# Will this change to a Trainium2 kernel pass its check?

The kernel runs 3 model parts in a row (llama1b, internvit, internlm) on the 8 cores of one Trainium2 chip. It is written with Tile and Bass and kept as a source tree under src/, which a build step joins into one file. The check builds it, runs it in the instruction-level simulator with the race detector on, and compares the outputs with a reference. The source before the change passes.

## The change

~~~diff
--- a/src/common/consts.py
+++ b/src/common/consts.py
@@ -18,9 +18,8 @@
     pool.mark(nc.gpsimd.memset(a.pick[:], 0.0))
     pool.settle()
     for place, value in ((a.kT[64:128], 0.0), (a.kT[64:65], 1.0), (a.qT[64:128], 0.0)):
-        e.at["pads"] = pool.mark(nc.gpsimd.memset(place, value))
+        e.at["pads"] = e.at["fills"] = pool.mark(nc.gpsimd.memset(place, value))
         pool.settle()
-    e.at["fills"] = pool.mark(nc.gpsimd.memset(a.own[:], 0.0))
 def bias_rows(e):
     nc, a, pool = e.nc, e.arena, e.pool
     e.at["half"] = pool.mark(nc.gpsimd.memset(a.half[:], -0.5))
--- a/src/common/env.py
+++ b/src/common/env.py
@@ -2,7 +2,7 @@
 from src.common.banks import Banks
 from src.common.exchange import Exchange
 from src.common.lanes import Gate, Lane
-from src.common.places import SLOTS
+from src.common.places import NOW
 from src.common.stream import Stream
 class Env:
     def __init__(self, tc, ins, outs):
@@ -14,7 +14,7 @@
         self.gates, self.at = [], {}
         self.arena = Arena(nc)
         self.banks = Banks(nc)
-        self.stream = Stream(self, self.arena.slots, SLOTS)
+        self.stream = Stream(self, self.arena.slots, NOW)
         self.exchange = Exchange(self)
     def gate(self, name, tensors):
         g = Gate(self.tc, name, tensors)
--- a/src/common/places.py
+++ b/src/common/places.py
@@ -1,9 +1,11 @@
 from math import prod
 from src.common.names import BF, F32
 SLOT, SLOTS = 8192, 12
+NOW = 10
 TOP = SLOT * SLOTS
 LATE = (TOP + 96448, TOP + 104640, TOP + 22048)
 PLAN = {
+    "hX": (SLOT * NOW, [128, 8, 768], BF),
     "ident": (TOP, [128, 128], BF),
     "mask": (TOP + 256, [128, 128], BF),
     "pick": (TOP + 512, [128, 208], BF),
@@ -34,6 +36,8 @@
     "hTA": (TOP + 22048, [128, 8, 768], BF),
     "silu": (TOP + 34336, [128, 2, 384], F32),
     "pT": (TOP + 37408, [128, 2, 6, 4, 128], BF),
+    "xnX": (TOP + 49696, [128, 2048], BF),
+    "hsX": (TOP + 53792, [128, 16, 3, 16], BF),
     "part": (TOP + 49696, [128, 3, 2048], BF),
     "recvA": (TOP + 61984, [128, 3, 2048], BF),
     "recvB": (TOP + 74272, [128, 3, 2048], BF),
--- a/src/common/stream.py
+++ b/src/common/stream.py
@@ -1,4 +1,4 @@
-SHARING = 29
+SHARING = 26
 class Stream:
     def __init__(self, e, tensors, now):
         self.e, self.tensors, self.gates = e, tensors, {}
--- a/src/common/vectors.py
+++ b/src/common/vectors.py
@@ -22,10 +22,10 @@
         e.at[name] = gate.raise_by(16)
 def load_biases(e):
     rows = e.arena.vecrows
-    e.act.wait(e.at["fills"])
+    e.sp.wait(e.at["fills"])
     gate = e.gate("biases", [rows])
     for name, (at, n) in BIASES.items():
-        e.nc.scalar.dma_start(out=rows[at : at + n, :], in_=e.ins[name][:].rearrange("(k p) -> k p", p=128)).then_inc(gate.sem, 16)
+        e.nc.sync.dma_start(out=rows[at : at + n, :], in_=e.ins[name][:].rearrange("(k p) -> k p", p=128)).then_inc(gate.sem, 16)
         e.at["bias_rows"] = gate.raise_by(16)
 def turn_biases(e):
     a, b = e.arena, e.banks.next(e.pe)
--- a/src/llama/config.py
+++ b/src/llama/config.py
@@ -1,4 +1,5 @@
 from src.common.config import Attention
 TILES, WIDTH = 6, 2048
+ROWS = (slice(0, 48), slice(64, 112))
 ATTENTION = Attention("1", 4, TILES, True, "adaa", q="qT", k="kT", v="v", p="pT", mix="mix", mixT="mixT", small="small", reads=1024, inv=16)
 
--- a/src/llama/front.py
+++ b/src/llama/front.py
@@ -3,7 +3,9 @@
 from src.common.names import AF
 from src.common.norm import inv_sqrt
 from src.common.turn import scaled, turn
+from src.llama import own
 from src.llama.config import TILES, WIDTH
+DIRECT = 3
 def factors(e, t):
     nc, a, act = e.nc, e.arena, e.act
     x, ss = e.stream.tensor(("x", t))[:, 0:WIDTH], a.small[:, t : t + 1]
@@ -30,25 +32,32 @@
 def project(e, t):
     queries(e, t)
     keys_values(e, t)
+def tokens(e, t, k):
+    if t < DIRECT:
+        return e.arena.xT[:, t % 2, k, :], e.at["xT", t, k // 8]
+    return own.turned(e, t, k), e.at["hX", "got"]
 def queries(e, t):
-    a, pe = e.arena, e.pe
+    pe = e.pe
     b, wq = e.banks.next(pe), view(e.stream.tensor("w_q"), [16, 256])
     for k in range(16):
-        pe.wait(e.at["xT", t, k // 8], e.stream.mark["w_q", k // 8])
-        e.nc.tensor.matmul(out=b.f[:, 0:256], lhsT=a.xT[:, t % 2, k, :], rhs=wq[:, k, :], start=k == 0, stop=k == 15)
+        x, ready = tokens(e, t, k)
+        pe.wait(ready, e.stream.mark["w_q", k // 8])
+        e.nc.tensor.matmul(out=b.f[:, 0:256], lhsT=x, rhs=wq[:, k, :], start=k == 0, stop=k == 15)
     e.at["q", t] = b
 def keys_values(e, t):
     nc, a, pe, act = e.nc, e.arena, e.pe, e.act
     b, wkv = e.at["q", t], view(e.stream.tensor("w_kv"), [2, 16, 64])
     pe.wait(e.stream.mark["w_kv"])
     for k in range(16):
-        ins = nc.tensor.matmul(out=b.f[:, 256:384], lhsT=a.xT[:, t % 2, k, :], rhs=wkv[:, :, k, :], start=k == 0, stop=k == 15)
+        ins = nc.tensor.matmul(out=b.f[:, 256:384], lhsT=tokens(e, t, k)[0], rhs=wkv[:, :, k, :], start=k == 0, stop=k == 15)
     e.at["qkv", t] = pe.mark(ins)
     if t == TILES - 1:
         e.stream.release("w_q", e.at["qkv", t])
         e.stream.release("w_kv", e.at["qkv", t])
-    act.wait(e.at["qkv", t], e.at["rs", t], e.at.get(("turned", t - 2)))
-    rs = a.small[:, 8 + t : 9 + t]
+        for slot in (10, 11):
+            e.stream.join(slot, e.at["qkv", t])
+    act.wait(e.at["qkv", t], e.at.get(("rs", t)), e.at.get(("turned", t - 2)))
+    rs = a.small[:, 8 + t : 9 + t] if t < DIRECT else 1.0
     e.at["qk", t] = act.mark(nc.scalar.activation(out=a.qk[:, t % 2], in_=b.f[:, 0:320], func=AF.Copy, scale=rs))
     b.free = e.at["v", t] = act.mark(nc.scalar.activation(out=a.v[:, t, 0, 0:64], in_=b.f[:, 320:384], func=AF.Copy, scale=rs))
 
--- a/src/llama/middle.py
+++ b/src/llama/middle.py
@@ -1,27 +1,18 @@
-from concourse import bass
 from src.common import rows, vectors
 from src.common.names import AF, AXIS, OP
 from src.common.norm import inv_sqrt, over_rms
 from src.common.turn import columns, scaled
-from src.llama.config import TILES, WIDTH
-ROWS = (slice(0, 48), slice(64, 112))
-def own(e, pid):
-    nc, a = e.nc, e.arena
-    gate = e.gate("own", [a.own])
+from src.llama.config import ROWS, WIDTH
+def clear(e):
     e.pool.wait(e.at["pick"], e.at["fills"])
     e.pool.settle()
-    e.at["x1_zero"] = e.pool.mark(nc.gpsimd.memset(a.x1[32:64, :], 0.0))
+    e.at["x1_zero"] = e.pool.mark(e.nc.gpsimd.memset(e.arena.x1[32:64, :], 0.0))
     e.pool.settle()
-    e.sp.wait(e.at["fills"])
-    for t in range(TILES):
-        r = rows.first_row(t)
-        nc.sync.dma_start(out=a.own[r : r + 16, :], in_=e.ins["llama1b_x"][bass.ds(pid * 16 + 128 * t, 16), :]).then_inc(gate.sem, 16)
-        e.at["own"] = gate.raise_by(16)
 def residual(e, half):
     nc, a, act, dve = e.nc, e.arena, e.act, e.dve
     rw, recv = ROWS[half], a.recvB if half else a.recvA
     e.pe.wait(e.at["pick"])
-    dve.wait(e.at["own"], e.at["pick"], e.at["x1_zero"])
+    dve.wait(e.at["own", half], e.at["pick"], e.at["x1_zero"])
     sq = a.small[rw, 40:44]
     cols = [slice(512 * q, 512 * q + 512) for q in range(4)]
     for q0 in (0, 2):
--- /dev/null
+++ b/src/llama/own.py
@@ -0,0 +1,34 @@
+from concourse import bass
+from src.common import vectors
+from src.common.names import AF, OP
+from src.common.norm import inv_sqrt, over_rms
+from src.common.rows import first_row
+from src.common.turn import columns
+from src.llama.config import ROWS, WIDTH
+def load(e, lane, pid, half):
+    a = e.arena
+    gate = e.gate(f"own{half}", [a.own])
+    for t in range(3 * half, 3 * half + 3):
+        r = first_row(t)
+        lane.eng.dma_start(out=a.own[r : r + 16, :], in_=e.ins["llama1b_x"][bass.ds(pid * 16 + 128 * t, 16), :]).then_inc(gate.sem, 16)
+        e.at["own", half] = gate.raise_by(16)
+def norm(e, _=0):
+    nc, a, act, rw = e.nc, e.arena, e.act, ROWS[1]
+    ss, rs = a.small[rw, 46:47], a.small[rw, 47:48]
+    act.wait(e.at["own", 1])
+    squared = act.mark(nc.scalar.activation(out=a.xnX[rw, :], in_=a.own[rw, :], func=AF.Square, accum_out=ss))
+    e.at["normedX"] = over_rms(e, a.own, a.xnX, rs, rw, 0, inv_sqrt(e, rs, ss, 1.0 / WIDTH, squared, rw))
+def spread(e, _=0):
+    nc, a, dve, g = e.nc, e.arena, e.dve, vectors.gain(e, "llama1b_g_a")
+    dve.wait(e.at["llama1b_g_a"])
+    def evacuate(b, k0, turned):
+        dve.wait(turned)
+        src = b.b[:].rearrange("p (k n) -> p k n", k=8)[:, :, 0:48].rearrange("p k (s i) -> p k s i", i=16)
+        gain = g[:, k0 : k0 + 8].unsqueeze(2).unsqueeze(3).broadcast_to([128, 8, 3, 16])
+        out = a.hsX[:, :, :, k0 : k0 + 8].rearrange("p i s k -> p k s i")
+        return dve.mark(nc.vector.tensor_tensor(out=out, in0=src, in1=gain, op=OP.mult))
+    last = columns(e, a.xnX, ROWS[1], 16, e.at["normedX"], evacuate)
+    e.exchange.send("hX", a.hX[:], a.hsX[:].rearrange("p i s k -> p (i s k)"), [a.hX, a.hsX], [last], repeat="R p f -> S p R f")
+def turned(e, t, k):
+    return e.arena.hX[:].rearrange("p r (i m) -> p (r i) m", i=16)[:, :, 16 * (t - 3) + k]
+
--- a/src/llama/plan.py
+++ b/src/llama/plan.py
@@ -1,4 +1,5 @@
 from src.common.stream import blocks, features, view
+FIRST = 5
 def loads(ins):
     w = lambda name: ins["llama1b_w_" + name]
     x = lambda t: (("x", t), lambda s: [(s[:, 0:2048], ins["llama1b_x"][128 * t : 128 * t + 128, :])])
@@ -7,7 +8,7 @@
         ("w_q", lambda s: [(view(s, [16, 256])[:, 8 * i : 8 * i + 8], features(w("q")[:, :], 16)[:, 8 * i : 8 * i + 8]) for i in range(2)]),
         x(1),
         ("w_kv", lambda s: [(view(s, [16, 64], 1024 * i), features(w(c)[:, :], 16)) for i, c in enumerate("kv")]),
-        *(x(t) for t in range(2, 6)),
+        x(2),
         ("w_o", lambda s: [(view(s, [2, 2048]), blocks(w("o")[:, :]))]),
     ]
     for j in range(0, 8, 2):
--- a/src/llama/rotary.py
+++ b/src/llama/rotary.py
@@ -1,10 +1,12 @@
 from src.common.names import OP
 from src.common.turn import turn
-def load(e, t):
-    gate = e.gate(f"trig{t}", [e.arena.trig])
+def load(e, lo, hi):
+    gate = e.gate(f"trig{lo}", [e.arena.trig])
     for i, name in enumerate(("cos", "sin")):
-        e.nc.scalar.dma_start(out=e.arena.trig[:, i, t], in_=e.ins["llama1b_" + name][128 * t : 128 * t + 128, :]).then_inc(gate.sem, 16)
-        e.at["trig", t] = gate.raise_by(16)
+        src = e.ins["llama1b_" + name][128 * lo : 128 * hi, :].rearrange("(t p) n -> p t n", p=128)
+        e.nc.sync.dma_start(out=e.arena.trig[:, i, lo:hi], in_=src).then_inc(gate.sem, 16)
+        done = gate.raise_by(16)
+    e.at.update({("trig", t): done for t in range(lo, hi)})
 def products(e, t):
     nc, a, dve, pool = e.nc, e.arena, e.dve, e.pool
     qk, ra, rb = a.qk[:, t % 2], a.rot_a, a.rot_b
--- a/src/llama/tail.py
+++ b/src/llama/tail.py
@@ -2,7 +2,7 @@
 from src.common.stream import view
 from src.common.matmul import share
 from src.common.names import OP
-from src.llama.middle import ROWS
+from src.llama.config import ROWS
 PIECE_PLACE = (("partL", 0), ("partL", 1), ("partR", 0), ("partR", 1), ("partL", 2), ("partL", 0), ("partL", 1))
 PIECE_SEND = ("r0", "r0", "r2", "r2", "r4", "r5", "r5")
 LEFT_SENDS = ((0, 2), (2, 4), (4, 5))
--- a/src/orders.py
+++ b/src/orders.py
@@ -1,6 +1,6 @@
 ATTENTION1 = """
-    f0 F0 q0 f1 F1 k0 R0 Q1 h0 H0 R1 F2 f2 F3 f3 S0 h1 Q2 D0 H1 F4 f4 M0 R2 Q3 h2 H2 S1 S2 D1 T0 M1 Q4 R3 D2 h3 H3 V0 M2 T1 X0 S3 D3 V1
-    T2 R4 W0 X1 V2 W1 X2 F5 f5 W2 h4 q5 H4 M3 k5 S4 R5 D4 T3 h5 V3 H5 M4 X3 A0 E0 w3 W3 B0 T4 S5 D5 V4 M5 X4 T5 W4 V5 X5 W5"""
+    F0 N0 q0 P0 f0 F1 k0 f1 R0 Q1 h0 H0 R1 F2 f2 S0 h1 Q2 D0 H1 M0 R2 S1 D1 T0 Q3 h2 H2 S2 M1 Q4 R3 D2 h3 H3 V0 M2 T1 X0 S3 D3 V1
+    T2 R4 W0 X1 V2 W1 X2 W2 h4 q5 H4 M3 k5 S4 R5 D4 T3 h5 V3 H5 M4 X3 A0 E0 w3 W3 B0 T4 S5 D5 V4 M5 X4 T5 W4 V5 X5 W5"""
 HIDDEN = "G0 G1 G2 A1 E1 G3 g4 B1 u4 G5 G6 G7 I0 I1 I2 I3 I4 I5 I6 I7"
 HAND_OVER = "L1 L2 L3 L4 L5 a0 n0 R0 p0 r2 a1 n1 r3 r4 p1 b0"
 LAYER2 = "r5 Q0 R3 Q1 v0 S0 D0 S1 S2"
--- a/src/schedule.py
+++ b/src/schedule.py
@@ -6,19 +6,17 @@
 from src.common.sections import section
 from src.internlm import plan as lm_plan
 from src.internvit import plan as iv_plan
-from src.llama import plan, rotary
-FIRST_LOADS = 13
+from src.llama import own, plan, rotary
 def start(e):
     loads = [*plan.loads(e.ins), *iv_plan.loads(e.ins), *lm_plan.loads(e.ins)]
-    e.stream.want(*loads[:FIRST_LOADS])
+    e.stream.want(*loads[: plan.FIRST])
+    rotary.load(e, 0, 3)
     vectors.load_gains(e, ["llama1b_g_a"], e.nc.scalar)
+    own.load(e, e.act, e.nc.scalar.partition_id(), 1)
     warm.start(e, 12)
-    rotary.load(e, 0)
     e.nc.scalar.preload_act_table_set(steps.EXP)
-    rotary.load(e, 1)
     consts.fill(e)
-    rotary.load(e, 2)
-    return loads[FIRST_LOADS:]
+    return loads[plan.FIRST :]
 def in_flight(*parts):
     return [way + part for way in ("got_", "sent_") for part in parts]
 def run(tc, ins, outs):
@@ -27,14 +25,14 @@
     e.y = rank0.buffers(nc, BF)
     queues = {mybir.EngineType.SP, mybir.EngineType.Activation}
     with tc.manual_schedule(engines=queues):
-        with section(e, "main", ["load32", "load33", "load34"]):
+        with section(e, "main", ["load29", "load30", "load31"]):
             held = start(e)
             pid = nc.sync.partition_id()
             steps.run_early(e, orders.ATTENTION1 + " " + orders.HIDDEN, pid, held)
             steps.run_late(e, orders.HAND_OVER)
             steps.run_late(e, orders.LAYER2)
         rank0.store(e, nc.sync, pid, "y0", (1, 6))
-        with section(e, "layer2", ["load36", *in_flight("y1a", "y1b")]):
+        with section(e, "layer2", ["load33", *in_flight("y1a", "y1b")]):
             steps.run_late(e, orders.LAYER2B)
         rank0.store(e, nc.sync, pid, "y0", (0, 6), rank0.RIGHT)
         rank0.store(e, nc.sync, pid, "y0", (0, 1))
--- a/src/steps.py
+++ b/src/steps.py
@@ -11,9 +11,9 @@
 from src.internvit import project as iv_project
 from src.internvit import tail as iv_tail
 from src.internvit import up as iv_up
-from src.llama import attention, front, hidden, middle, rotary, tail
+from src.llama import attention, front, hidden, middle, own, rotary, tail
 EARLY = {
-    "F": front.columns, "f": front.factors, "Q": front.project, "q": front.queries, "k": front.keys_values, "R": rotary.products,
+    "N": own.norm, "P": own.spread, "F": front.columns, "f": front.factors, "Q": front.project, "q": front.queries, "k": front.keys_values, "R": rotary.products,
     "h": rotary.sums, "H": rotary.heads, "S": attention.scores, "D": attention.maxima,
     "M": attention.max_rows, "T": attention.weights, "V": attention.values, "X": attention.columns, "W": attention.output,
     "A": middle.residual, "E": middle.scale, "B": middle.spread, "G": lambda e, j: hidden.run(e, 0, j), "I": lambda e, j: hidden.run(e, 1, j),
@@ -27,26 +27,31 @@
     "b": rank0.part, "w": warm.keep, "y": lm_front.norm, "z": lm_front.spread, "K": lm_up.run, "J": lm_down.run, "O": lm_tail.run,
 }
 EXP, GELU, SILU = "natural_log_exp_and_others", "gelu_apprx_tanh_and_others", "silu_and_others"
+def more(e, held, n, mark):
+    e.sp.wait(mark)
+    e.stream.want(*held[:n])
+    del held[:n]
 def after_early(e, step, pid, held):
-    if step == "F0":
-        for t in (3, 4, 5):
-            rotary.load(e, t)
-    elif step == "k0":
+    if step == "k0":
         consts.picker(e)
-    elif step == "F3":
+    elif step == "F2":
+        rotary.load(e, 3, 6)
         vectors.load_biases(e)
         vectors.load_gains(e, [n for n in vectors.GAINS if n != "llama1b_g_a"], e.nc.sync)
+        more(e, held, 3, e.at["hX", "got"])
     elif step == "Q2":
         consts.bias_rows(e)
     elif step == "W0":
-        middle.own(e, pid)
+        middle.clear(e)
+        own.load(e, e.sp, pid, 0)
         vectors.turn_biases(e)
-    if step == "B0":
+    elif step == "A0":
+        more(e, held, 2, e.at["o2", "got"])
+    elif step == "B0":
         attention.send(e, 3)
-    if step in ("B0", "B1"):
-        now = held[:4] if step == "B0" else held[4:]
-        e.sp.wait(e.at["h" + step[1], "got"])
-        e.stream.want(*now)
+        more(e, held, 4, e.at["h0", "got"])
+    elif step == "B1":
+        more(e, held, len(held), e.at["h1", "got"])
     elif step == "W5":
         through = [lane.last() for lane in (e.pe, e.act, e.dve, e.pool)]
         e.stream.join(12, *through)
~~~

## Review

The diff puts hX, xnX and hsX into PLAN and starts the stream with ten slots. The first question is which tiles of PLAN lie on the bytes of hX at SLOT * 10, of xnX at TOP + 49696 and of hsX at TOP + 53792.

~~~text
$ cat -n src/common/places.py | sed -n '1,80p'
1	from math import prod
2	from src.common.names import BF, F32
3	SLOT, SLOTS = 8192, 12
4	TOP = SLOT * SLOTS
5	LATE = (TOP + 96448, TOP + 104640, TOP + 22048)
6	PLAN = {
7	    "ident": (TOP, [128, 128], BF),
8	    "mask": (TOP + 256, [128, 128], BF),
9	    "pick": (TOP + 512, [128, 208], BF),
10	    "cols": (TOP + 928, [128, 8], F32),
11	    "gains": (TOP + 960, [128, 80], BF),
12	    "z": (TOP + 1312, [128, 2, 4, 65], BF),
13	    "small": (TOP + 2368, [128, 48], F32),
14	    "eps": (TOP + 2560, [128, 1], F32),
15	    "small2": (TOP + 112832, [128, 64], F32),
16	    "biased": (TOP + 113088, [128, 128], BF),
17	    "bias49": (TOP + 113344, [128, 32], BF),
18	    "half": (TOP + 113408, [128, 1], F32),
19	    "x1": (TOP + 2592, [128, 2048], F32),
20	    "own": (TOP + 10784, [128, 2048], BF),
21	    "y0": (TOP + 10784, [128, 2048], BF),
22	    "xn": (TOP + 14880, [128, 2048], BF),
23	    "junk": (TOP + 14880, [128, 2048], BF),
24	    "xn2": (TOP + 14880, [128, 1024], BF),
25	    "brow": (TOP + 16928, [33, 1024], BF),
26	    "hs": (TOP + 18976, [128, 2, 16, 48], BF),
27	    "vecrows": (TOP + 18976, [128, 128], BF),
28	    "hs2a": (TOP + 18976, [128, 8, 32], BF),
29	    "hs2b": (TOP + 19488, [128, 8, 48], BF),
30	    "hs3a": (TOP + 20256, [128, 8, 16], BF),
31	    "hs3b": (TOP + 20512, [128, 8, 64], BF),
32	    "hs4": (TOP + 21536, [128, 16, 16], BF),
33	    "blank": (TOP + 22048, [128, 512], BF),
34	    "hTA": (TOP + 22048, [128, 8, 768], BF),
35	    "silu": (TOP + 34336, [128, 2, 384], F32),
36	    "pT": (TOP + 37408, [128, 2, 6, 4, 128], BF),
37	    "part": (TOP + 49696, [128, 3, 2048], BF),
38	    "recvA": (TOP + 61984, [128, 3, 2048], BF),
39	    "recvB": (TOP + 74272, [128, 3, 2048], BF),
40	    "xT": (TOP + 86560, [128, 2, 16, 128], BF),
41	    "qkT": (TOP + 94752, [128, 5, 768], BF),
42	    "v": (TOP + 102432, [128, 6, 1, 65], BF),
43	    "qk": (TOP + 103232, [128, 2, 5, 64], F32),
44	    "rot_a": (TOP + 105792, [128, 5, 64], F32),
45	    "rot_b": (TOP + 107072, [128, 5, 64], F32),
46	    "turned": (TOP + 108352, [128, 2, 5, 64], BF),
47	    "trig": (TOP + 109632, [128, 3, 6, 32], BF),
48	    "mix": (TOP + 110784, [128, 2, 4, 64], BF),
49	    "mixT": (TOP + 111808, [128, 2, 2, 128], BF),
50	    "hTB": (TOP + 37408, [128, 8, 768], BF),
51	    "hid": (TOP + 49696, [128, 8, 768], BF),
52	    "partL": (TOP + 61984, [128, 5, 1024], BF),
53	    "recvL": (TOP + 72224, [128, 5, 1024], BF),
54	    "recvR": (TOP + 22048, [128, 7, 1024], BF),
55	    "flat": (TOP + 91680, [128, 1024], BF),
56	    "h2Ta": (TOP + 36384, [128, 8, 256], BF),
57	    "h2Tb": (TOP + 40480, [128, 8, 384], BF),
58	    "v2": (TOP + 46624, [128, 5, 2, 65], BF),
59	    "v2T": (TOP + 47936, [128, 640], BF),
60	    "mix2": (TOP + 47936, [128, 2, 2, 64], BF),
61	    "mix2T": (TOP + 48448, [128, 2, 1, 128], BF),
62	    "q2T": (TOP + 82464, [128, 2, 640], BF),
63	    "k2T": (TOP + 85024, [128, 2, 640], BF),
64	    "p2T": (TOP + 66080, [128, 2, 5, 2, 128], BF),
65	    "part2": (TOP + 36384, [128, 5, 1024], BF),
66	    "recv2": (TOP + 72224, [128, 5, 1024], BF),
67	    "wo2": (TOP + 87584, [128, 1024], BF),
68	    "partR": (TOP + 89632, [128, 2, 1024], BF),
69	    "x1b": (TOP + 87584, [128, 1024], F32),
70	    "h3Ta": (TOP + 93728, [128, 8, 128], BF),
71	    "h3Tb": (TOP + 36384, [128, 8, 512], BF),
72	    "hid2": (TOP + 82464, [128, 4, 640], BF),
73	    "recvM": (TOP + 46624, [128, 1, 1024], BF),
74	    "partM": (TOP + 61984, [128, 5, 1024], BF),
75	    "y1": (TOP + 91680, [128, 1024], BF),
76	    "h4T": (TOP + 49696, [128, 8, 256], BF),
77	    "recv4a": (TOP + 53792, [128, 8, 96], BF),
78	    "recv4b": (TOP + 55328, [128, 8, 96], BF),
79	    "y4": (TOP + 56864, [128, 128], BF),
80	    "part4a": (TOP + 57888, [128, 8, 96], BF),
~~~

PLAN shows part at TOP + 49696, so its first 4096-byte row covers xnX and its second row covers hsX from TOP + 53792. Hazard: a write of part over hsX while the hX exchange still reads it. The step W is attention.output in the diff; what does it wait on before it writes part?

~~~text
$ cat -n src/llama/attention.py | sed -n '1,60p'
1	from src.common import mix, softmax
2	from src.common.stream import view
3	from src.common.rows import BY_ROWS
4	from src.llama.config import ATTENTION as C
5	def scores(e, t):
6	    softmax.scores(e, C, t, [e.at["heads", t], e.at["mask"], e.at["pads"]])
7	def maxima(e, t):
8	    softmax.maxima(e, C, t)
9	def max_rows(e, t):
10	    softmax.max_rows(e, C, t)
11	def weights(e, t):
12	    softmax.weights(e, C, t)
13	def values(e, t):
14	    mix.values(e, C, t)
15	def columns(e, t):
16	    mix.columns(e, C, t)
17	def output(e, t):
18	    a = e.arena
19	    part = a.part[:, t % 3, :]
20	    mix.output(e, C, t, view(e.stream.tensor("w_o"), [2, 2048]), part, [e.stream.mark["w_o"]], [e.at.get((f"o{t - 3}", "sent"))])
21	    if t == C.tiles - 1:
22	        e.stream.release("w_o", e.at["1part", t, "pe"])
23	    if t != 3:
24	        send(e, t)
25	def send(e, t):
26	    a = e.arena
27	    dst = a.recvB if t > 2 else a.recvA
28	    after = [e.at["1part", t, q] for q in range(4)]
29	    e.exchange.send(f"o{t}", dst[:, t % 3 : t % 3 + 1, :], a.part[:, t % 3 : t % 3 + 1, :], [dst, a.part], after, **BY_ROWS)
~~~

From the diff's hunk in src/common/stream.py: what happens to slots 10 and 11 that start outside the stream?

~~~text
$ cat -n src/common/stream.py | sed -n '1,75p'
1	SHARING = 29
2	class Stream:
3	    def __init__(self, e, tensors, now):
4	        self.e, self.tensors, self.gates = e, tensors, {}
5	        self.queue, self.free, self.slot_of, self.mark, self.n = [], [(s, ()) for s in range(now)], {}, {}, 0
6	        self.touched = set()
7	    def want(self, *loads):
8	        self.queue += loads
9	        self.feed()
10	    def feed(self):
11	        e = self.e
12	        while self.queue and self.free:
13	            key, parts = self.queue.pop(0)
14	            s, marks = self.free.pop(0)
15	            self.n += 1
16	            e.sp.wait(*marks)
17	            if self.n > SHARING or s not in self.gates:
18	                self.gates[s] = e.gate(f"load{self.n:02d}", [self.tensors[s]])
19	            gate = self.gates[s]
20	            how = {} if key[0] == "x" or key in ("w_q", "w_kv", "w_o") else dict(max_dma_last_dim=2048)
21	            for i, (out, src) in enumerate(parts(self.tensors[s])):
22	                if i and key == "w_q":
23	                    gate = e.gate(f"load{self.n:02d}b", [self.tensors[s]])
24	                e.nc.sync.dma_start(out=out, in_=src, **how).then_inc(gate.sem, 16)
25	                self.mark[key] = self.mark[key, i] = gate.raise_by(16)
26	            self.slot_of[key] = s
27	            self.touched.add(s)
28	    def tensor(self, key):
29	        self.touched.add(self.slot_of[key])
30	        return self.tensors[self.slot_of[key]]
31	    def release(self, key, *marks):
32	        self.free.append((self.slot_of[key], marks))
33	        self.feed()
34	    def join(self, slot, *marks):
35	        self.free.append((slot, marks))
36	        self.feed()
37	def view(slot, shape, at=0):
38	    n = 1
39	    for s in shape:
40	        n *= s
41	    names = "abcd"[: len(shape)]
42	    return slot[:, at : at + n].rearrange(f"p ({' '.join(names)}) -> p {' '.join(names)}", **dict(zip(names, shape)))
43	def features(w, k):
44	    return w.rearrange("(p k) n -> p k n", k=k)
45	def blocks(w):
46	    return w.rearrange("(k p) n -> p k n", p=128)
~~~

attention.output line 20 passes the load mark of w_o as ready and, as free, only the sent mark of o(t-3), which is absent for t 0 to 2. With the diff's NOW of 10, stream lines 5 and 34 show that slots 10 and 11 first enter free by join. To find out: what exactly does exchange.send mark as sent and got?

~~~text
$ cat -n src/common/exchange.py | sed -n '1,75p'
1	from src.common.names import ALL
2	class Exchange:
3	    def __init__(self, e):
4	        self.e, self.first, self.sent = e, True, []
5	    def send(self, name, out, src, tensors, after, repeat=None, rearrange=None, **sizes):
6	        e = self.e
7	        got, sent = e.gate("got_" + name, tensors[:1]), e.gate("sent_" + name, tensors[1:])
8	        e.pool.wait(*after, *self.sent[:-3])
9	        extra = dict(bir_kernel_barrier=ALL) if self.first else {}
10	        self.first = False
11	        kind = dict(repeat=repeat) if repeat else dict(rearrange=rearrange)
12	        e.nc.gpsimd.remote_dma_broadcast_einops(out, src, remote_sem=got.sem, local_sem=sent.sem, sizes=sizes or None, **kind, **extra)
13	        e.at[name, "got"] = got.raise_by(16)
14	        e.at[name, "sent"] = sent.raise_by(e.nc.gpsimd.remote_dma_broadcast_local_sem_inc)
15	        self.sent.append(e.at[name, "sent"])
16	    def credit(self, name, buffers, after):
17	        e = self.e
18	        gate, said = e.gate("credit_" + name, []), e.gate("said_" + name, [])
19	        e.pool.wait(*after)
20	        word = e.nc.gpsimd.remote_sem_update_broadcast(gate.sem, said.sem, replica_group_size=8, release=buffers)
21	        e.at[name] = gate.raise_by(word.ins.remote_sem_inc())
22	        e.at[name, "sent"] = said.raise_by(word.ins.local_sem_inc())
~~~

From attention.py line 20: which waits does mix.output put before the copies into part?

~~~text
$ cat -n src/common/mix.py | sed -n '1,60p'
1	from src.common.matmul import share
2	from src.common.names import OP
3	from src.common.turn import turn
4	def values(e, c, t, ready=(), free=()):
5	    nc, a, pe, dve = e.nc, e.arena, e.pe, e.dve
6	    p, v, n = getattr(a, c.p), getattr(a, c.v), t + 1 if c.causal else c.tiles
7	    b = e.banks.next(pe)
8	    pe.wait(e.at[c.tag + "exp", t], *ready)
9	    for h in range(c.heads):
10	        for r in range(n):
11	            ins = nc.tensor.matmul(out=b.f[:, 65 * h : 65 * h + 65], lhsT=p[:, t % 2, r, h, :], rhs=v[:, r, h % v.shape[2], :], start=r == 0, stop=r == n - 1)
12	    e.at[c.tag + "values", t] = pe.mark(ins)
13	    o = b.f[:, 0 : 65 * c.heads].rearrange("p (h n) -> p h n", h=c.heads)
14	    at = c.inv + c.heads * (t % 2)
15	    inv = getattr(a, c.small)[:, at : at + c.heads].unsqueeze(2)
16	    dve.wait(e.at[c.tag + "values", t], e.at.get((c.tag + "mix", t - 2)))
17	    dve.wait(dve.mark(nc.vector.reciprocal(out=inv, in_=o[:, :, 64:65])), e.at.get((c.tag + "mixT", t - 2)), *free)
18	    halves, heads = (lambda x: x.rearrange("p (e j) n -> p e j n", e=2)), getattr(a, c.mix)[:, t % 2].rearrange("p (j e) n -> p e j n", e=2)
19	    b.free = e.at[c.tag + "mix", t] = dve.mark(nc.vector.tensor_tensor(out=heads, in0=halves(o[:, :, 0:64]), in1=halves(inv).broadcast_to([128, 2, c.heads // 2, 64]), op=OP.mult))
20	def columns(e, c, t):
21	    a, dve, mix, mixT = e.arena, e.dve, getattr(e.arena, c.mix), getattr(e.arena, c.mixT)
22	    b = e.banks.next(e.pe)
23	    e.pe.wait(e.at[c.tag + "mix", t])
24	    n = c.heads // 2
25	    e.at[c.tag + "mixT", t] = turn(e, b, [mix[:, t % 2, 2 * j : 2 * j + 2, :] for j in range(n)])
26	    dve.wait(e.at[c.tag + "mixT", t], e.at.get((c.tag + "part", t - 2, "pe")))
27	    b.free = e.at[c.tag + "mixed", t] = dve.mark(dve.copy(mixT[:, t % 2], b.b[:, 0 : 128 * n].rearrange("p (j n) -> p j n", j=n)))
28	def output(e, c, t, wo, part, ready=(), free=()):
29	    mixT = getattr(e.arena, c.mixT)
30	    e.pe.wait(e.at[c.tag + "mixed", t], *ready)
31	    for q, lane in enumerate(c.out_lanes):
32	        cols = slice(512 * q, 512 * q + 512)
33	        pairs = [(mixT[:, t % 2, j, :], wo[:, j, cols]) for j in range(c.heads // 2)]
34	        e.at[c.tag + "part", t, "pe"], e.at[c.tag + "part", t, q] = share(e, pairs, part[:, cols], e.act if lane == "a" else e.dve, free)
~~~

From the diff's hunk in src/steps.py: what do the steps do in after_early?

~~~text
$ cat -n src/steps.py | sed -n '1,80p'
1	from src.common import consts, rank0, vectors, warm
2	from src.internlm import down as lm_down
3	from src.internlm import front as lm_front
4	from src.internlm import tail as lm_tail
5	from src.internlm import up as lm_up
6	from src.internvit import attention as iv_attention
7	from src.internvit import down as iv_down
8	from src.internvit import fold as iv_fold
9	from src.internvit import front as iv_front
10	from src.internvit import middle as iv_middle
11	from src.internvit import project as iv_project
12	from src.internvit import tail as iv_tail
13	from src.internvit import up as iv_up
14	from src.llama import attention, front, hidden, middle, rotary, tail
15	EARLY = {
16	    "F": front.columns, "f": front.factors, "Q": front.project, "q": front.queries, "k": front.keys_values, "R": rotary.products,
17	    "h": rotary.sums, "H": rotary.heads, "S": attention.scores, "D": attention.maxima,
18	    "M": attention.max_rows, "T": attention.weights, "V": attention.values, "X": attention.columns, "W": attention.output,
19	    "A": middle.residual, "E": middle.scale, "B": middle.spread, "G": lambda e, j: hidden.run(e, 0, j), "I": lambda e, j: hidden.run(e, 1, j),
20	    "g": lambda e, j: hidden.gate(e, 0, j), "u": lambda e, j: hidden.up(e, 0, j), "w": warm.keep,
21	}
22	LATE = {
23	    "L": tail.left, "a": tail.sum_left, "n": iv_front.norm, "p": iv_front.spread, "R": lambda e, i: (tail.right(e, 2 * i), tail.right(e, 2 * i + 1)), "r": tail.right, "Y": tail.sum_right,
24	    "Q": iv_project.run, "v": iv_project.value_rows, "S": iv_attention.scores, "D": iv_attention.maxima, "M": iv_attention.max_rows,
25	    "T": iv_attention.weights, "V": iv_attention.values, "X": iv_attention.columns, "W": iv_attention.output,
26	    "N": iv_middle.norm, "P": iv_middle.spread, "U": iv_up.run, "G": iv_down.run, "Z": iv_tail.run,
27	    "b": rank0.part, "w": warm.keep, "y": lm_front.norm, "z": lm_front.spread, "K": lm_up.run, "J": lm_down.run, "O": lm_tail.run,
28	}
29	EXP, GELU, SILU = "natural_log_exp_and_others", "gelu_apprx_tanh_and_others", "silu_and_others"
30	def after_early(e, step, pid, held):
31	    if step == "F0":
32	        for t in (3, 4, 5):
33	            rotary.load(e, t)
34	    elif step == "k0":
35	        consts.picker(e)
36	    elif step == "F3":
37	        vectors.load_biases(e)
38	        vectors.load_gains(e, [n for n in vectors.GAINS if n != "llama1b_g_a"], e.nc.sync)
39	    elif step == "Q2":
40	        consts.bias_rows(e)
41	    elif step == "W0":
42	        middle.own(e, pid)
43	        vectors.turn_biases(e)
44	    if step == "B0":
45	        attention.send(e, 3)
46	    if step in ("B0", "B1"):
47	        now = held[:4] if step == "B0" else held[4:]
48	        e.sp.wait(e.at["h" + step[1], "got"])
49	        e.stream.want(*now)
50	    elif step == "W5":
51	        through = [lane.last() for lane in (e.pe, e.act, e.dve, e.pool)]
52	        e.stream.join(12, *through)
53	        e.stream.join(13, *through)
54	    elif step == "I0":
55	        tail.clear(e)
56	        iv_fold.run(e, 0, [e.at["columns", 1]])
57	    elif step == "I4":
58	        iv_fold.run(e, 1, [e.at["fold", 0]])
59	    elif step == "I7":
60	        e.at["hTB free"] = e.pe.last()
61	        e.nc.scalar.preload_act_table_set(EXP)
62	SENDS = {
63	    "L2": lambda e: tail.send_left(e, 0), "L4": lambda e: tail.send_left(e, 1), "L5": lambda e: tail.send_left(e, 2),
64	    "b0": lambda e: tail.send_right(e, 0, 2), "r7": lambda e: tail.send_right(e, 2, 4), "P0": lambda e: tail.send_right(e, 4, 5),
65	    "W0": lambda e: iv_attention.send(e, 0, 1), "W2": lambda e: iv_attention.send(e, 1, 3), "W4": lambda e: iv_attention.send(e, 3, 5),
66	    "G0": lambda e: (iv_down.send(e, 0, 1), tail.send_right(e, 5, 7)), "G2": lambda e: iv_down.send(e, 1, 3), "G4": lambda e: iv_down.send(e, 3, 5),
67	}
68	TABLES = {"N1": GELU, "U3": SILU}
69	def after_late(e, step):
70	    halves = {"R": f"r{2 * int(step[1:]) + 1}"}.get(step[0], step)
71	    if halves in SENDS:
72	        SENDS[halves](e)
73	    if step in TABLES:
74	        e.nc.scalar.preload_act_table_set(TABLES[step])
75	    if step == "r10":
76	        e.exchange.credit("part2 free", [e.arena.h3Tb[:]], [e.at[o, "sent"] for o in ("o20", "o21", "o23")])
77	    if step == "L2":
78	        iv_front.ones(e)
79	        iv_fold.biases(e)
80	    elif step == "p1":
~~~

exchange.py lines 8 and 15 make Pool wait on all but the last three sent marks; line 13 marks got for hX, line 14 sent for hsX. mix.output hands the free list to share. run_early was not shown in these lines. From mix.py line 34: which waits does share put before its copy?

~~~text
$ cat -n src/common/matmul.py | sed -n '1,30p'
1	from src.common.names import AF
2	def chain(e, out, pairs, start=True, stop=True):
3	    last = len(pairs) - 1
4	    for i, (lhsT, rhs, *marks) in enumerate(pairs):
5	        e.pe.wait(*marks)
6	        ins = e.nc.tensor.matmul(out=out, lhsT=lhsT, rhs=rhs, start=start and i == 0, stop=stop and i == last)
7	    return e.pe.mark(ins)
8	def share(e, pairs, dst, lane, free=()):
9	    rows = dst.shape[0]
10	    b = e.banks.next(e.pe)
11	    done = chain(e, b.f[0:rows, 0 : dst.shape[1]], pairs)
12	    lane.wait(done, *free)
13	    b.free = lane.mark(lane.copy(dst, b.f[0:rows, 0 : dst.shape[1]]))
14	    return done, b.free
15	def product(e, gate, up, silu, out, view, free_silu=(), free_out=()):
16	    nc, act, dve = e.nc, e.act, e.dve
17	    (bg, mg), (bu, mu) = gate, up
18	    act.wait(mg, *free_silu)
19	    bg.free = act.mark(nc.scalar.activation(out=silu, in_=bg.f[:, 0:384], func=AF.Silu))
20	    dve.wait(mu, bg.free, *free_out)
21	    bu.free = dve.mark(nc.vector.tensor_mul(out=out, in0=view(bu.f[:, 0:384]), in1=view(silu)))
22	    return bu.free
~~~

share line 12 waits on its own matmuls and on the free list, which is empty of exchange marks for t 0 to 2. Hazard left: the W1 copy over hsX. Also to be weighed: turning with 48 rows at partition 64, gate clears, slots 10 and 11. Does any line of src read a sent mark, the through list of steps.py or the Pool queue so as to cover hsX?

~~~text
$ grep -rnE '"sent"|sent_|\.sent|in_flight|through|def section|remote_dma|\.credit' src
src/llama/tail.py:41:        free = [e.at["l0", "sent"]] if i < 2 else [e.at["fold", 1]]
src/llama/tail.py:43:        free = [e.at["2values", 4]] if i == 4 else [e.at["r0", "sent"]]
src/llama/attention.py:20:    mix.output(e, C, t, view(e.stream.tensor("w_o"), [2, 2048]), part, [e.stream.mark["w_o"]], [e.at.get((f"o{t - 3}", "sent"))])
src/llama/hidden.py:17:    sent = [e.at[f"o{t}", "sent"] for t in (3, 4, 5)]
src/internvit/down.py:9:    free = [e.at["r4", "sent"], e.at["r5", "sent"]] if u else [e.at["2values", 4]]
src/internvit/attention.py:11:    softmax.weights(e, C, u, [e.at["l1", "sent"], e.at["l2", "sent"]])
src/internvit/middle.py:18:            lane.wait(e.at["2part", 4, "pe"], e.at["r2", "sent"])
src/schedule.py:22:def in_flight(*parts):
src/schedule.py:23:    return [way + part for way in ("got_", "sent_") for part in parts]
src/schedule.py:37:        with section(e, "layer2", ["load36", *in_flight("y1a", "y1b")]):
src/schedule.py:43:        with section(e, "layer3", in_flight("y2a", "y2b")):
src/internlm/down.py:25:            lane.wait(ready, e.at["m3", "sent"])
src/common/rank0.py:33:    got, sent = e.gate("got_" + name, [out]), e.gate("sent_" + name, [])
src/common/rank0.py:43:            g.remote_dma(dst(rank), src, got.sem, sent.sem, pid=to.peer_pid, routing_id=to.peer_routing_id, dma_engine_mask=to.peer_dma_mask)
src/common/rank0.py:51:    e.at[name, "got"], e.at[name, "sent"] = got.raise_by(arrivals), sent.raise_by(16 * len(pairs))
src/common/sections.py:4:def section(e, name, in_flight=()):
src/common/sections.py:12:        on_its_own = [g for g in e.gates if g.name.startswith(tuple(in_flight))]
src/common/exchange.py:4:        self.e, self.first, self.sent = e, True, []
src/common/exchange.py:7:        got, sent = e.gate("got_" + name, tensors[:1]), e.gate("sent_" + name, tensors[1:])
src/common/exchange.py:8:        e.pool.wait(*after, *self.sent[:-3])
src/common/exchange.py:12:        e.nc.gpsimd.remote_dma_broadcast_einops(out, src, remote_sem=got.sem, local_sem=sent.sem, sizes=sizes or None, **kind, **extra)
src/common/exchange.py:14:        e.at[name, "sent"] = sent.raise_by(e.nc.gpsimd.remote_dma_broadcast_local_sem_inc)
src/common/exchange.py:15:        self.sent.append(e.at[name, "sent"])
src/common/exchange.py:22:        e.at[name, "sent"] = said.raise_by(word.ins.local_sem_inc())
src/steps.py:51:        through = [lane.last() for lane in (e.pe, e.act, e.dve, e.pool)]
src/steps.py:52:        e.stream.join(12, *through)
src/steps.py:53:        e.stream.join(13, *through)
src/steps.py:76:        e.exchange.credit("part2 free", [e.arena.h3Tb[:]], [e.at[o, "sent"] for o in ("o20", "o21", "o23")])
src/steps.py:86:        e.exchange.credit("hid free", [t[:] for t in (e.arena.h4T, e.arena.recv4a, e.arena.recv4b, e.arena.y4)], [e.at["down"]])
~~~

The sent marks listed in src are those of other sends; hX sent enters the list of exchange.py line 15 and is waited on by Pool only at the fourth send after it. So no share copy waits for it. What do the docs say of source reads and the local semaphore of a remote broadcast?

~~~text
$ grep -rnE 'local_sem|remote_dma_broadcast_einops|source.*(reus|overwrit)|race.detect' docs
(library or docs, not printed)
~~~

The grep over docs did not settle whether a received remote increment orders the local source read. Which lines of collectives.md say when the source bytes may be overwritten?

~~~text
$ grep -rnE 'local_sem|overwrit|reuse|still (being )?read' docs/trainium-docs/collectives.md
(library or docs, not printed)
~~~

collectives.md settles nothing about source bytes. The open point remains whether the got wait of Q3, which stands before W1 in ATTENTION1 of the diff, also covers the reads of hsX. Which library lines describe local_sem as the end of the source reads?

~~~text
$ grep -rnE '(local_sem|remote_sem).*(read|source|send|sent|wait|finish|complete|overwr|all )|(read|source|overwr|complete).*(local_sem)' lib/concourse
(library or docs, not printed)
~~~

The library lines on resets of the DMA descriptor rings do not settle when the source bytes are free; the hazard of hsX stays likely. Still open in the diff's own.py: columns is called with ROWS[1], 48 rows at partition 64. How does turn.columns wait, and which lhsT rows and identity does it use?

~~~text
$ cat -n src/common/turn.py | sed -n '1,50p'
1	from src.common.names import OP
2	def turn(e, bank, pieces, width=128):
3	    for i, piece in enumerate(pieces):
4	        n = piece.shape[0]
5	        at = bank.b[0 : piece.free_size(), width * i : width * i + n]
6	        lo = piece.start_partition()
7	        ins = e.nc.tensor.transpose(out=at, in_=piece, identity=e.arena.ident[lo : lo + n, lo : lo + n])
8	    return e.pe.mark(ins)
9	def columns(e, src, rows, blocks, ready, evacuate):
10	    block = src[:, 0 : 128 * blocks].rearrange("p (f k) -> p k f", k=blocks)
11	    e.pe.wait(*ready)
12	    for k0 in range(0, blocks, 8):
13	        b = e.banks.next(e.pe)
14	        b.free = evacuate(b, k0, turn(e, b, [block[rows, k0 + k, :] for k in range(8)]))
15	    return b.free
16	def scaled(e, out, src, gain, bias=None):
17	    nc, dve = e.nc, e.dve
18	    n = out.shape[2]
19	    wide = lambda v: v.unsqueeze(2).broadcast_to([128, v.shape[1], n])
20	    read = dve.mark(nc.vector.tensor_tensor(out=out, in0=src, in1=wide(gain), op=OP.mult))
21	    if bias is None:
22	        return read, read
23	    dve.wait(read)
24	    return read, dve.mark(nc.vector.tensor_tensor(out=out, in0=out, in1=wide(bias), op=OP.add))
~~~

turn.py lines 4 to 14 answer the question: the identity block follows the source's start partition, and PE waits on the ready marks, so 48 rows at partition 64 are consistent. One strong hazard stands, the W1 copy over hsX. The question for the check: does the detector report that pair?

## Verdict

1. The change adds an hX exchange whose source is hsX, 16*3*16 BF values or 1536 bytes from TOP + 53792 (diff of places.py).
2. part starts at TOP + 49696 (places.py:37) with rows of 2048*2 = 4096 bytes, so row 1 starts at 53792, on hsX. Before the change hsX did not exist, and part needed no wait in its first round.
3. W1 writes part[:, 1]. As free, attention.py:20 gives only the sent mark of o(t-3), absent for t = 1. mix.py:34 passes it to share, and matmul.py:12 waits on the matmuls and that empty entry.
4. hX sent is marked in exchange.py:14. Line 8 makes Pool wait on all but the last three sends, so the first such wait stands before the fourth send after hX, behind W1. The grep over src shows no other wait on it.
5. Q3 waits on hX got. That is the gate passed as remote_sem (exchange.py:12), not the sent one. The detector likely does not count got as an order, but this was not read.
6. xnX under part row 0 is read by PE transposes (turn.py:7), and PE runs W0 later: closed.
7. turn.py:4-7 handles partition 64: closed. Slots 10 and 11 join only after qkv 5 (diff; stream.py:16): closed. Load gate names, the sp queue and the unfilled own rows were not traced to the end and stay open, judged lighter.

Forecast: data race.

## The check

~~~text
tile_stack_llama1b_internvit_internlm.py: 51 modules, 1528 lines
E   concourse.bass_interp.WorkerRaceCondition: Worker process crashed during simulation: 1 (exit code 1), 2 (exit code 1), 3 (exit code 1), 4 (exit code 1), 5 (exit code 1), 6 (exit code 1), 7 (exit code 1), 8 (exit code 1)
E   Worker 1 raised bass_rust.RaceCondition: Single-core race (core 0)
E   WRITE(timed_kernel/part_142) without proper synchronization with prior op READ(timed_kernel/hsX_141) that updates sent_hX to 16, but this WRITE only waited on sent_hX >= 0. The prior op reads the source of core 0's remote-DMA group 0: 2 of 8 directions arrived; core 0 semaphore 115: arrival value 2, this WRITE is ordered after 16; core 6 semaphore 115: arrival value 4, this WRITE is ordered after 0 (semaphore values counted in increments since the start of the program).
E   Prior Instruction I-326 :  PL RemoteDMABroadcastHostgenTriggerAnt out=[dt.bfloat16@timed_kernel/hX_109_set:[[6144, 128], [1, 6144]]] in=[dt.bfloat16@timed_kernel/hsX_141_set:[[768, 128], [1, 768]]] contiguous_bytes=1536 remote_sem=115 remote_sem_name=got_hX local_sem_update=SyncUpdate(sync_type='semaphore', id=116, ant_name='sent_hX', update_mode='sem-add-imm', update_value=16, update_reg=None) src_stride_d=0 src_stride_i=262144 src_stride_j=0 dst_stride_s=1536 dst_stride_i=262144 dst_stride_j=0 dim_i=128 dim_j=1 dst_shared=False cce=0 cce_dtype=0 replica_group_size=8 port_peer_only=False  layer=timed_kernel
E   Current Instruction I-859 : ACT TensorCopy wait:S[pe]>=48 out=[dt.bfloat16@timed_kernel/part_142_set+2048:[[6144, 128], [1, 512]]] in=[dt.float32@banks_set+3584:[[4096, 128], [1, 512]]]  update:S[act]++1 layer=timed_kernel
E   Prior READ AP: PhysicalAccessPattern(ap=[[768, 128], [1, 768]], offset=0, dtype=dt.bfloat16, dynamic_ap_info=None, memref='timed_kernel/hsX_141', memsetref='timed_kernel/hsX_141_set', shape_register=None, bass_ap=None)
E   Current WRITE AP: PhysicalAccessPattern(ap=[[6144, 128], [1, 512]], offset=2048, dtype=dt.bfloat16, dynamic_ap_info=None, memref='timed_kernel/part_142', memsetref='timed_kernel/part_142_set', shape_register=None, bass_ap=None)
E   Shadow view of prior READ:185
E   Shadow view of current WRITE:567
E   Prior Instruction Traceback:
E     File "test_sim_stack_llama1b_internvit_internlm.py", line 1161, in test_tile_stack_llama1b_internvit_internlm
E       _rtest()
E     File "test_sim_stack_llama1b_internvit_internlm.py", line 867, in test_tile_stack_llama1b_internvit_internlm
E       _ret = tile_stack_llama1b_internvit_internlm_kernel(tc, ins, outs)
E     File "src/main.py:6, in tile_stack_llama1b_internvit_internlm_kernel
E       schedule__run(tc, ins, outs)
E     File "src/schedule.py:31, in schedule__run
E       steps__run_early(e, orders__ATTENTION1 + " " + orders__HIDDEN, pid, held)
E     File "src/steps.py:100, in steps__run_early
E       steps__EARLY[step[0]](e, int(step[1]))
E     File "src/llama/own.py:31, in llama_own__spread
E       e.exchange.send("hX", a.hX[:], a.hsX[:].rearrange("p i s k -> p (i s k)"), [a.hX, a.hsX], [last], repeat="R p f -> S p R f")
E     File "src/common/exchange.py:12, in send
E       e.nc.gpsimd.remote_dma_broadcast_einops(out, src, remote_sem=got.sem, local_sem=sent.sem, sizes=sizes or None, **kind, **extra)
E     File "concourse/bass.py", line 830, in remote_dma_broadcast_einops
E   Current Instruction Traceback:
E     File "test_sim_stack_llama1b_internvit_internlm.py", line 1161, in test_tile_stack_llama1b_internvit_internlm
E       _rtest()
E     File "test_sim_stack_llama1b_internvit_internlm.py", line 867, in test_tile_stack_llama1b_internvit_internlm
E       _ret = tile_stack_llama1b_internvit_internlm_kernel(tc, ins, outs)
E     File "src/main.py:6, in tile_stack_llama1b_internvit_internlm_kernel
E       schedule__run(tc, ins, outs)
E     File "src/schedule.py:31, in schedule__run
E       steps__run_early(e, orders__ATTENTION1 + " " + orders__HIDDEN, pid, held)
E     File "src/steps.py:100, in steps__run_early
E       steps__EARLY[step[0]](e, int(step[1]))
E     File "src/llama/attention.py:20, in llama_attention__output
E       common_mix__output(e, llama_config__ATTENTION, t, common_stream__view(e.stream.tensor("w_o"), [2, 2048]), part, [e.stream.mark["w_o"]], [e.at.get((f"o{t - 3}", "sent"))])
E     File "src/common/mix.py:34, in common_mix__output
...
E     File "src/common/lanes.py:18, in copy
E       return (self.eng.copy if self.name == "act" else self.eng.tensor_copy)(out=out, in_=in_)
E   caused by RuntimeError: in instruction I-859: OpDebugInfo(OpDebugInfoData { op_name: None, tensorizer_id: None, filename: Some("tile_stack_llama1b_internvit_internlm.py"), lineno: Some(196), bass_funcname: Some("common_lanes__Lane.copy"), kernel_name: Some("test_tile_stack_llama1b_internvit_internlm:timed_kernel"), 
E   (The other workers' errors are in this exception's `raised`, and on stderr.)
1 failed
~~~

## Finding the cause

The run answered that the detector reports the W1 copy over hsX: part offset 2048, ordered only after sent_hX >= 0, and the got_hX wait did not cover it. The question for this run: does the copy pass once it waits for hX sent, and does another hazard follow?

The message names a READ of hsX by the hX broadcast (own.py:31), which raises sent_hX to 16, and an ACT copy that WRITES part at element offset 2048, which waited on sent_hX >= 0. places.py in the diff puts hsX at TOP + 53792, which is part (TOP + 49696) plus one row of 2048 * 2 = 4096 bytes, so the write is part row 1 in step W1. attention.py:20 passes as free the mark (o(t-3), sent), which is absent for t = 1, and matmul.py:12 therefore waits on PE alone. For got_hX (semaphore 115) the message has this WRITE ordered after 16 on core 0, but after 0 on core 6, so the wait on core 0's got_hX did not cover the whole read. The change laid hsX under part and left attention.py:20 as it was.

~~~diff
--- a/src/llama/attention.py
+++ b/src/llama/attention.py
@@ -17,7 +17,7 @@
 def output(e, t):
     a = e.arena
     part = a.part[:, t % 3, :]
-    mix.output(e, C, t, view(e.stream.tensor("w_o"), [2, 2048]), part, [e.stream.mark["w_o"]], [e.at.get((f"o{t - 3}", "sent"))])
+    mix.output(e, C, t, view(e.stream.tensor("w_o"), [2, 2048]), part, [e.stream.mark["w_o"]], [e.at.get((f"o{t - 3}", "sent"), e.at["hX", "sent"])])
     if t == C.tiles - 1:
         e.stream.release("w_o", e.at["1part", t, "pe"])
     if t != 3:
~~~

The copies of W0, W1 and W2 on both lanes wait for sent_hX at 16, so the reported pair should be ordered. For t 3 to 5 the wait stays on o(t-3) sent. The kernel likely passes, though load gate names and the unfilled own rows were not traced to the end.

~~~text
tile_stack_llama1b_internvit_internlm.py: 51 modules, 1528 lines
Relative error of output 0 in the simulator: 4.124e-03
Relative error of output 1 in the simulator: 5.459e-03
Relative error of output 2 in the simulator: 6.619e-03
1 passed
~~~

## Why

The change places hsX, the source of the hX exchange, at TOP + 53792 in src/common/places.py, where row 1 of part begins. In src/llama/attention.py the output step passed the sent mark of o(t-3) as its only free mark; for t = 1 there is none, so the copy into part row 1 had no wait on sent_hX. The check reported a RaceCondition: an ACT copy writing part, ordered only after sent_hX >= 0, against the broadcast's read of hsX, which updates sent_hX to 16. With the hX sent mark as fallback for t 0 to 2, the check passed; the runs do not isolate t = 1 from t = 0 and 2. In these runs, the copy over the source of the hX exchange failed without a wait on sent_hX and held with it.

Read before the verdict: src/common/places.py:1-80, src/llama/attention.py:1-60, src/common/stream.py:1-75, src/common/exchange.py:1-75, src/common/mix.py:1-60, src/steps.py:1-80, src/common/matmul.py:1-30, src/common/turn.py:1-50.
